# Will this change to a Trainium2 kernel pass its check?

The kernel runs 3 model parts in a row (bertl, mixerl, mpt1b) on the 8 cores of one Trainium2 chip. It is written with Tile and Bass and kept as a source tree under src/, which a build step joins into one file. The check builds it, runs it in the instruction-level simulator with the race detector on, and compares the outputs with a reference. The source before the change passes.

## The change

~~~diff
--- a/src/bertl/ffn.py
+++ b/src/bertl/ffn.py
@@ -3,11 +3,11 @@
 from src.common.ffn import down_unit, up_unit
 from src.common.tokens import OWN
 from src.common.weave import Done, Need
-def up_part(k, n, h, hid, at):
+def up_part(k, n, h, hid, at, loads=0):
     x, w = k[f"x1_all{n}"], WIDTHS[n] // OWN
     out = hid[:, h, at : at + w, :].rearrange("p i (r q) -> p r i q", q=OWN)
     rhs = lambda j: x[:, :, j, :]
-    return up_unit(k, k["w_up"], h, w * 128, rhs, K_STEPS, out, "p (r i q) -> p r i q", dict(r=8, q=OWN), k["b_up"])
+    return up_unit(k, k["w_up"], h, w * 128, rhs, K_STEPS, out, "p (r i q) -> p r i q", dict(r=8, q=OWN), k["b_up"], loads)
 def down(k, which, t, who):
     hid, part = k[f"hid_{which}"], k[f"part_{which}"]
     return down_unit(k, k["w_down"], lambda j: hid[:, j, t, :], HIDDEN_TILES, 0, part[:, t, :], who)
@@ -23,9 +23,7 @@
             for b in ("hid", "part", "rcv"):
                 k.keep(f"{b}_first", k.buf(f"{b}_first"))
         for h in range(HIDDEN_TILES):
-            yield up_part(k, n, h, k["hid_first"], at)
-            if n == 0 and h == 0:
-                yield Done("ffn_begun")
+            yield up_part(k, n, h, k["hid_first"], at, 1 if n < 2 and h else 0)
         end = at + WIDTHS[n] // OWN
         for t in range(at, end):
             yield down(k, "first", t, "vs")
--- a/src/bertl/norm_m.py
+++ b/src/bertl/norm_m.py
@@ -6,6 +6,8 @@
     n2, y0 = k.buf(f"n2_{which}"), k.keep(f"y0_{which}", k.buf(f"y0_{which}"))
     v = total.value()
     mean, rstd = norm.stats(k, v, rows, EPS)
+    if which == "first":
+        k.stream.push(4, k.last_stats)
     norm.affine(k, y0, v, mean, rstd, k["row_gm"][:rows, :], k["row_bm"][:rows, :], n2[:rows, :])
     return Step(v=4.2)
 def first(k):
--- a/src/common/ffn.py
+++ b/src/common/ffn.py
@@ -4,11 +4,12 @@
 ACT = mybir.ActivationFunctionType
 def gelu_cost(n):
     return 0.28 + n / 1200
-def up_unit(k, weight, h, n, rhs, steps, out, pattern, sizes, bias=None):
+def up_unit(k, weight, h, n, rhs, steps, out, pattern, sizes, bias=None, loads=0):
     ps = k.banks.single()
     chain(k, ps[:, :n], [(weight[:, j, h * 128 : (h + 1) * 128], rhs(j)) for j in range(steps)])
     src = ps[:, :n].rearrange(pattern, **sizes)
-    k.last_gelu = k.nc.scalar.activation(out=out, in_=src, func=ACT.Gelu_apprx_tanh, bias=0.0 if bias is None else bias[:, h : h + 1], scale=1.0)
+    gelu = k.nc.scalar.activation(out=out, in_=src, func=ACT.Gelu_apprx_tanh, bias=0.0 if bias is None else bias[:, h : h + 1], scale=1.0)
+    k.stream.push(loads, gelu)
     return Step(pe=mm(steps, n), s=gelu_cost(n), slack=gelu_cost(n))
 def down_unit(k, weight, lhs, steps, column, out, who):
     ps = k.banks.pair()
--- a/src/common/norm.py
+++ b/src/common/norm.py
@@ -7,7 +7,7 @@
     nc, n = k.nc, v.shape[1] // CHUNK
     st, mv = k.turn("bn_stats"), k.turn("bn_mv")
     for c in range(n):
-        nc.vector.bn_stats(out=st[:rows, c, :], in_=v[:, c * CHUNK : (c + 1) * CHUNK])
+        k.last_stats = nc.vector.bn_stats(out=st[:rows, c, :], in_=v[:, c * CHUNK : (c + 1) * CHUNK])
     nc.vector.bn_aggr(out=mv[:rows, 0:2], in_=st[:rows, :n, :])
     nc.vector.tensor_scalar(out=mv[:rows, 2:3], in0=mv[:rows, 1:2], scalar1=eps, scalar2=None, op0=ALU.add)
     nc.gpsimd.tensor_tensor(out=mv[:rows, 3:4], in0=mv[:rows, 2:3], in1=k.consts.minus_half[:rows, :], op=ALU.pow)
--- a/src/common/program.py
+++ b/src/common/program.py
@@ -2,16 +2,17 @@
 from src.common.arena import Arena
 from src.common.banks import Banks
 from src.common.consts import Consts
+from src.common.stream import Stream
 from src.plan import BUFFERS, MOMENTS
 class Program:
     def __init__(self, tc, ins, outs):
         self.tc, self.nc, self.ins, self.outs = tc, tc.nc, ins, outs
         self.stack = ExitStack()
-        self.kept, self.turns, self.last_send, self.last_gelu = {}, {}, None, None
+        self.kept, self.turns, self.last_send = {}, {}, None
     def __enter__(self):
         self.arena = Arena(self, BUFFERS, MOMENTS)
         self.banks = Banks(self)
-        self.consts = Consts(self)
+        self.consts, self.stream = Consts(self), Stream(self)
         return self
     def __exit__(self, *exc):
         self.stack.close()
--- a/src/common/stream.py
+++ b/src/common/stream.py
@@ -7,6 +7,14 @@
         load = (engine or k.nc.sync).dma_start(out=x.out, in_=x.in_)
         if after is not None:
             wait_for(k, load, after, "keeps the links free")
+class Stream:
+    def __init__(self, k):
+        self.k, self.queue = k, []
+    def add(self, loads):
+        self.queue += loads
+    def push(self, n, after):
+        issue(self.k, self.queue[:n], after=after)
+        del self.queue[:n]
 def by_partition(k, name, weight):
     t = k.keep(name, k.buf(name))
     return [Load(t, weight.rearrange("(p j) n -> p j n", p=128))]
--- a/src/mixerl/channel_ffn.py
+++ b/src/mixerl/channel_ffn.py
@@ -14,7 +14,7 @@
     for h in range(HIDDEN_TILES):
         out = hid[:, h, :, :].rearrange("p i (r q) -> p r i q", q=16)
         rhs = lambda j: every[:, :, j, :]
-        yield up_unit(k, k["w_cup"], h, n * 128, rhs, K_STEPS, out, "p (r i q) -> p r i q", dict(r=8, q=16), k["b_fold"])
+        yield up_unit(k, k["w_cup"], h, n * 128, rhs, K_STEPS, out, "p (r i q) -> p r i q", dict(r=8, q=16), k["b_fold"], 1 if which == "crit" else 0)
     for t in range(n):
         yield down_unit(k, k["w_cdown"], lambda j: hid[:, j, t, :], HIDDEN_TILES, 0, part[:, t, :], "vs" if which == "crit" else "ss")
         if which == "crit" or t == n - 1:
--- a/src/mixerl/channel_norm.py
+++ b/src/mixerl/channel_norm.py
@@ -10,6 +10,7 @@
     nc, x2, n = k.nc, k.keep("x2", k.buf("x2")), k.buf("nc")
     nc.vector.tensor_tensor(out=x2, in0=k["y0_first"], in1=k["deltaR"].rearrange("p r c -> p (r c)"), op=ALU.add)
     norm.normalize(k, n, x2, *norm.stats(k, x2, ROWS, EPS))
+    k.stream.push(2, k.last_stats)
     yield Step(v=4.5)
     ps = flip(k, n, ROWS)
     for name, lo, hi, copy in (("crit", 0, CRIT, nc.vector.tensor_copy), ("rest", CRIT, ROWS, nc.vector.tensor_copy)):
--- a/src/mixerl/token_mix.py
+++ b/src/mixerl/token_mix.py
@@ -13,7 +13,8 @@
     for j in range(HIDDEN_TILES):
         chain(k, ps[:, j, :], [(w_tu[:, r, j * 128 : (j + 1) * 128], hx[:, r, :]) for r in range(CORES)])
     for j in range(HIDDEN_TILES):
-        nc.scalar.activation(out=uT[:, j, :], in_=ps[:, j, :], func=ACT.Gelu_apprx_tanh, bias=k["b_tu"][:, j : j + 1], scale=1.0)
+        gelu = nc.scalar.activation(out=uT[:, j, :], in_=ps[:, j, :], func=ACT.Gelu_apprx_tanh, bias=k["b_tu"][:, j : j + 1], scale=1.0)
+    k.stream.push(2, gelu)
     yield Step(pe=mm(32, 128), s=1.4)
     acc, delta = k.banks.pair(), k.buf("delta")
     for i in range(6):
--- a/src/mpt1b/loads.py
+++ b/src/mpt1b/loads.py
@@ -1,14 +1,11 @@
-from src.common.stream import Load, issue
-def load(k, name, weight, parts):
-    view = weight.rearrange("(j p) n -> p j n", p=128)
-    step = view.shape[1] // 4
-    for n in parts:
-        t = k.keep(f"{name}{n}", k.buf(f"{name}{n}"))
-        issue(k, [Load(t, view[:, n * step : (n + 1) * step, :])], after=k.last_gelu)
-def load_up(k, parts):
-    load(k, "w_pup", k.ins["mpt1b_w_up"], parts)
-def load_down(k, parts):
-    load(k, "w_pdown", k.ins["mpt1b_w_down"], parts)
+from src.common.stream import Load
+def queue(k):
+    for name, weight in (("w_pup", k.ins["mpt1b_w_up"]), ("w_pdown", k.ins["mpt1b_w_down"])):
+        view = weight.rearrange("(j p) n -> p j n", p=128)
+        each = view.shape[1] // 8
+        for n in range(4):
+            t = k.keep(f"{name}{n}", k.buf(f"{name}{n}"))
+            k.stream.add([Load(t[:, a : a + each, :], view[:, 2 * n * each + a : 2 * n * each + a + each, :]) for a in (0, each)])
 class Quarters:
     def __init__(self, k, name, steps):
         self.parts, self.each = [k[f"{name}{n}"] for n in range(4)], steps // 4
--- a/src/schedule.py
+++ b/src/schedule.py
@@ -16,14 +16,11 @@
     yield from pnorm.lane(k)
 def side_work(k):
     yield Need("x1_0")
+    ploads.queue(k)
     yield Idle("v")
     yield mloads.prepare(k)
     yield Idle("v")
     yield fold.fold(k)
-def late_loads(k):
-    yield Need("ffn_begun")
-    ploads.load_up(k, range(4))
-    ploads.load_down(k, range(4))
 def outputs(k):
     yield Need("y0_rest")
     yield Need("n3_sent")
@@ -42,9 +39,9 @@
         bloads.load_late(k)
         mloads.load(k)
         Weaver().run([
-            spine(k), tail(k), norm_m.rest(k), channel_ffn.finish(k, "rest"), outputs(k), mlp.finish(k), mlp.lane(k),
-            late_loads(k), softmax.lane(k), scores.lane(k), oproj.lane(k, 0), oproj.lane(k, 1), channel_ffn.lane(k, "crit"),
+            spine(k), tail(k), norm_m.rest(k), channel_ffn.finish(k, "rest"), outputs(k), mlp.finish(k),
+            softmax.lane(k), scores.lane(k), oproj.lane(k, 0), oproj.lane(k, 1), channel_ffn.lane(k, "crit"),
             channel_norm.residual(k), side_work(k), bffn.lane_first(k), qkv.lane(k), bffn.lane_rest(k),
-            channel_ffn.lane(k, "rest"),
+            channel_ffn.lane(k, "rest"), mlp.lane(k),
         ])
 
~~~

## Review

The change moves the mpt1b weight loads from one burst to a queue pushed in slices. What does src/schedule.py show of the order of the lanes and of the needs around side_work and late_loads?

~~~text
$ cat -n src/schedule.py | sed -n '1,60p'
1	from concourse import mybir
2	from src.bertl import ffn as bffn, loads as bloads, norm_m, oproj, qkv, scores, softmax
3	from src.common.outputs import send_tiles
4	from src.common.warm import warm
5	from src.common.weave import Done, Idle, Need, Weaver
6	from src.mixerl import channel_ffn, channel_norm, fold, loads as mloads, token_mix, token_norm
7	from src.mpt1b import loads as ploads, mlp, norm as pnorm
8	ENGINES = {mybir.EngineType.PE, mybir.EngineType.Activation, mybir.EngineType.DVE, mybir.EngineType.SP}
9	def spine(k):
10	    yield from norm_m.first(k)
11	    yield from token_norm.lane(k)
12	    yield from token_mix.lane(k)
13	    yield from channel_norm.lane(k)
14	def tail(k):
15	    yield from channel_ffn.finish(k, "crit")
16	    yield from pnorm.lane(k)
17	def side_work(k):
18	    yield Need("x1_0")
19	    yield Idle("v")
20	    yield mloads.prepare(k)
21	    yield Idle("v")
22	    yield fold.fold(k)
23	def late_loads(k):
24	    yield Need("ffn_begun")
25	    ploads.load_up(k, range(4))
26	    ploads.load_down(k, range(4))
27	def outputs(k):
28	    yield Need("y0_rest")
29	    yield Need("n3_sent")
30	    yield Need("m_rest_sent")
31	    send_tiles(k, k.buf("y0_all_first"), k["y0_first"], k.outs[0], range(6))
32	    send_tiles(k, k.buf("y0_all_rest"), k["y0_rest"], k.outs[0], range(6, 10))
33	    yield Done("y0_out", 0, 14.0)
34	    yield Need("y1_rest")
35	    send_tiles(k, k.buf("y1_all_crit"), k["y1_crit"], k.outs[1], range(2))
36	    send_tiles(k, k.buf("y1_all_rest"), k["y1_rest"][32:, :], k.outs[1], range(2, 6))
37	    yield Done("y1_out", 0, 8.5)
38	def run(k):
39	    with k.tc.manual_schedule(engines=ENGINES):
40	        bloads.load_early(k)
41	        warm(k, 9)
42	        bloads.load_late(k)
43	        mloads.load(k)
44	        Weaver().run([
45	            spine(k), tail(k), norm_m.rest(k), channel_ffn.finish(k, "rest"), outputs(k), mlp.finish(k), mlp.lane(k),
46	            late_loads(k), softmax.lane(k), scores.lane(k), oproj.lane(k, 0), oproj.lane(k, 1), channel_ffn.lane(k, "crit"),
47	            channel_norm.residual(k), side_work(k), bffn.lane_first(k), qkv.lane(k), bffn.lane_rest(k),
48	            channel_ffn.lane(k, "rest"),
49	        ])
~~~

The lanes and their order were shown: side_work waits for x1_0, late_loads waits for ffn_begun, and mlp.lane stands seventh. How does the weaver in src/common/weave.py choose between lanes, and what happens when a needed name never arrives?

~~~text
$ cat -n src/common/weave.py | sed -n '1,80p'
1	from typing import NamedTuple
2	COLUMNS = 1900.0
3	TINY = 0.065
4	class Step(NamedTuple):
5	    pe: float = 0.0
6	    v: float = 0.0
7	    s: float = 0.0
8	    slack: float = 0.0
9	    lag: float = 0.0
10	class Need(NamedTuple):
11	    event: str
12	class Done(NamedTuple):
13	    event: str
14	    lag: float = 0.0
15	    net: float = 0.0
16	class Idle(NamedTuple):
17	    engine: str
18	def mm(n, columns):
19	    return n * max(columns / COLUMNS, TINY)
20	class Lane:
21	    def __init__(self, work):
22	        self.work, self.ready, self.need, self.last = work, 0.0, None, 0.0
23	class Weaver:
24	    def __init__(self, begin=4.5, warm=17.0, slow=1.6):
25	        self.now, self.clock, self.events, self.net = begin, {"v": begin, "s": begin}, {}, 0.0
26	        self.warm, self.slow = warm, slow
27	    def start(self, lane):
28	        if lane.need is None:
29	            return lane.ready
30	        if isinstance(lane.need, Idle):
31	            return max(lane.ready, self.clock[lane.need.engine])
32	        at = self.events.get(lane.need.event)
33	        return None if at is None else max(lane.ready, at)
34	    def step(self, lane):
35	        lane.need = None
36	        try:
37	            op = next(lane.work)
38	        except StopIteration:
39	            return False
40	        if isinstance(op, (Need, Idle)):
41	            lane.need = op
42	        elif isinstance(op, Done):
43	            at = max(self.now, lane.last)
44	            if op.net:
45	                at = self.net = max(self.net, at) + op.net
46	            self.events[op.event] = at + op.lag
47	        else:
48	            self.now += op.pe * (self.slow if self.now < self.warm else 1.0)
49	            lane.last = self.now
50	            for e, cost in (("v", op.v), ("s", op.s)):
51	                if cost:
52	                    self.clock[e] = max(self.clock[e], self.now) + cost
53	                    lane.last = max(lane.last, self.clock[e])
54	            lane.ready = max(self.now, lane.last - op.slack) + op.lag
55	        return True
56	    def run(self, works):
57	        lanes = [Lane(w) for w in works]
58	        while lanes:
59	            starts = [(self.start(x), x) for x in lanes]
60	            lane = next((x for at, x in starts if at is not None and at <= self.now), None)
61	            if lane is None:
62	                known = [at for at, _ in starts if at is not None]
63	                assert known, f"lanes wait for {[x.need for x in lanes]}"
64	                self.now = min(known)
65	            elif not self.step(lane):
66	                lanes.remove(lane)
~~~

The order of lanes is known from src/schedule.py, and mlp.lane is moved to the end by the change. What does src/mpt1b/mlp.py need before it reads the quarters of the two weights?

~~~text
$ cat -n src/mpt1b/mlp.py | sed -n '1,60p'
1	from concourse import mybir
2	from src.common.exchange import to_owners
3	from src.common.ffn import down_piece, up_unit
4	from src.common.mm import chain
5	from src.common.outputs import send_columns
6	from src.common.weave import Done, Need, Step, mm
7	from src.mpt1b.config import CHUNKS, HIDDEN_TILES, K_STEPS, ROWS, WIDTH
8	from src.mpt1b.loads import Quarters
9	def lane(k):
10	    yield Need("n3")
11	    every, hid = k["n3_all"], k.buf("hid3T")
12	    w_up, w_down = Quarters(k, "w_pup", K_STEPS), Quarters(k, "w_pdown", HIDDEN_TILES)
13	    for h in range(HIDDEN_TILES):
14	        out = hid[:, h, :, :].rearrange("p i (r q) -> p r i q", q=16)
15	        yield up_unit(k, w_up, h, 256, lambda j: every[:, :, j, :], K_STEPS, out, "p (r i q) -> p r i q", dict(r=8, q=16))
16	    part, rcv = k.buf("part3"), k.keep("rcv3", k.buf("rcv3"))
17	    for c in range(CHUNKS):
18	        for t in range(2):
19	            yield down_piece(k, w_down, lambda j: hid[:, j, t, :], HIDDEN_TILES, c * WIDTH, part[:, c, t, :], "vs"[t])
20	        to_owners(k, rcv[:, c, :, :], part[:, c, :, :], "R (S q) i c -> S (R q) i c", stream=f"rs{c % 3}", last=True, q=16)
21	        yield Done(f"p{c}", 2.6, 1.5)
22	def finish(k):
23	    for c in range(CHUNKS):
24	        yield Need(f"p{c}")
25	        ps, y2 = k.banks.single(), k.buf("y2", c)
26	        chain(k, ps[:ROWS, :], [(k.consts.pick(t, ROWS), k["rcv3"][:, c, t, :]) for t in range(2)])
27	        at = c * WIDTH % 1024
28	        k.nc.vector.tensor_tensor(out=y2, in0=ps[:ROWS, :], in1=k["y1_crit"][:ROWS, at : at + WIDTH], op=mybir.AluOpType.add)
29	        yield Step(pe=mm(2, WIDTH), v=0.7)
30	        send_columns(k, k.buf("y2_all", c), y2, k.outs[2], c * WIDTH, stream="y2")
~~~

mlp.lane needs n3 only. The buffers of the program are named in src/plan.py according to the import in the change. Where do the entries for w_pup and w_pdown lie?

~~~text
$ cat -n src/plan.py | sed -n '1,80p'
1	from src.bertl.plan import BUFFERS as BERTL
2	from src.common.arena import F32, Buf
3	from src.common.consts import WIDE
4	from src.mixerl.plan import BUFFERS as MIXERL
5	from src.mpt1b.plan import BUFFERS as MPT1B
6	MOMENTS = ("load", "proj", "att", "oproj", "ffn", "ffn5", "norm", "tok", "chan", "mffn", "p.up", "p.down", "end")
7	SHARED = {
8	    "eye": Buf((128, 128), "load", "end"),
9	    "picks": Buf((128, 2 * WIDE), "load", "end"),
10	    "ones": Buf((1, 128), "load", "end"),
11	    "eye_ones": Buf((81, 80), "load", "end"),
12	    "minus_half": Buf((128, 1), "load", "end", F32),
13	    "bn_stats": Buf((128, 2, 6), "load", "end", F32, slots=4),
14	    "bn_mv": Buf((128, 4), "load", "end", F32, slots=4),
15	}
16	BUFFERS = {**SHARED, **BERTL, **MIXERL, **MPT1B}
~~~

What moments and shapes does src/mpt1b/plan.py give to w_pup0 to w_pup3 and w_pdown0 to w_pdown3?

~~~text
$ cat -n src/mpt1b/plan.py | sed -n '1,14p'
1	from src.common.arena import Buf
2	from src.mpt1b.config import CHUNKS, ROWS, WIDTH
3	BUFFERS = {
4	    **{f"w_pup{n}": Buf((128, 4, 1024), "ffn", "end") for n in range(4)},
5	    **{f"w_pdown{n}": Buf((128, 2, 2048), "ffn5", "end") for n in range(4)},
6	    "n3": Buf((ROWS, 1024), "mffn", "mffn"),
7	    "n3T": Buf((128, 16, ROWS), "mffn", "p.up"),
8	    "n3_all": Buf((128, 8, 16, ROWS), "chan", "p.down"),
9	    "hid3T": Buf((128, 8, 2, 128), "p.up", "p.down"),
10	    "part3": Buf((128, CHUNKS, 2, WIDTH), "p.down", "end"),
11	    "rcv3": Buf((128, CHUNKS, 2, WIDTH), "mffn", "end"),
12	    "y2": Buf((ROWS, WIDTH), "p.down", "end", slots=CHUNKS),
13	    "y2_all": Buf((128, 2, WIDTH), "p.up", "end", slots=CHUNKS),
14	}
~~~

The mixerl entries of the joined plan have not been shown yet. Which buffers does src/mixerl/plan.py hold?

~~~text
$ cat -n src/mixerl/plan.py | sed -n '1,38p'
1	from src.common.arena import F32, Buf
2	from src.mixerl.config import CRIT, ROWS
3	T, C, Y = "tok", "chan", "mffn"
4	BUFFERS = {
5	    "w_tu": Buf((ROWS, 8, 512), "load", T),
6	    "w_td": Buf((128, 4, 768), "load", T),
7	    "td_raw": Buf((2, 384), "load", "ffn"),
8	    "b_td": Buf((128, 6), "load", T, F32),
9	    "row_gt": Buf((128, 1024), "load", T),
10	    "row_bt": Buf((128, 1024), "load", T),
11	    "row_bcd": Buf((128, 1024), "load", Y),
12	    "b_c16": Buf((128, 8), "load", T),
13	    "b_fold": Buf((128, 4), "load", Y, F32),
14	    "nt": Buf((ROWS, 1024), T, T, F32),
15	    "h_t": Buf((ROWS, 1024), T, C),
16	    "hx": Buf((ROWS, 8, 128), "ffn5", T),
17	    "uT": Buf((128, 4, 128), T, C),
18	    "delta": Buf((128, 6, 128), T, C),
19	    "deltaR": Buf((ROWS, 8, 128), "ffn5", C),
20	    "x2": Buf((ROWS, 1024), C, "end", F32),
21	    "nc": Buf((ROWS, 1024), C, Y),
22	    "h2T_crit": Buf((128, 8, CRIT), C, Y),
23	    "h2T_rest": Buf((128, 8, ROWS - CRIT), C, Y),
24	    "h2_crit": Buf((128, 8, 8, CRIT), T, Y),
25	    "h2_rest": Buf((128, 8, 8, ROWS - CRIT), T, Y),
26	    "w_cup": Buf((128, 8, 512), "load", Y),
27	    "w_cdown": Buf((128, 4, 1024), "load", Y),
28	    "hid2_crit": Buf((128, 4, 2, 128), C, Y),
29	    "part2_crit": Buf((128, 2, 1024), C, Y),
30	    "rcv2_crit": Buf((128, 2, 1024), C, Y),
31	    "hid2_rest": Buf((128, 4, 4, 128), Y, "p.up"),
32	    "part2_rest": Buf((128, 4, 1024), Y, "end"),
33	    "rcv2_rest": Buf((128, 4, 1024), Y, "end"),
34	    "y1_crit": Buf((CRIT, 1024), Y, "end"),
35	    "y1_rest": Buf((ROWS, 1024), Y, "end"),
36	    "y1_all_crit": Buf((CRIT, 8, 1024), "p.up", "end"),
37	    "y1_all_rest": Buf((ROWS - CRIT, 8, 1024), "p.up", "end"),
38	}
~~~

The plans give w_pup moments ffn to end and w_pdown moments ffn5 to end. Hazards to settle: slice waits, queue count, engine order. When does src/bertl/ffn.py allocate hid_first and read x1_all?

~~~text
$ cat -n src/bertl/ffn.py | sed -n '1,44p'
1	from src.bertl.config import HIDDEN_TILES, K_STEPS, WIDTHS
2	from src.common.exchange import to_owners
3	from src.common.ffn import down_unit, up_unit
4	from src.common.tokens import OWN
5	from src.common.weave import Done, Need
6	def up_part(k, n, h, hid, at):
7	    x, w = k[f"x1_all{n}"], WIDTHS[n] // OWN
8	    out = hid[:, h, at : at + w, :].rearrange("p i (r q) -> p r i q", q=OWN)
9	    rhs = lambda j: x[:, :, j, :]
10	    return up_unit(k, k["w_up"], h, w * 128, rhs, K_STEPS, out, "p (r i q) -> p r i q", dict(r=8, q=OWN), k["b_up"])
11	def down(k, which, t, who):
12	    hid, part = k[f"hid_{which}"], k[f"part_{which}"]
13	    return down_unit(k, k["w_down"], lambda j: hid[:, j, t, :], HIDDEN_TILES, 0, part[:, t, :], who)
14	def send(k, which, n, a, z):
15	    part, rcv = k[f"part_{which}"], k[f"rcv_{which}"]
16	    to_owners(k, rcv[:, a:z, :], part[:, a:z, :], "R (S q) i c -> S (R q) i c", stream=f"rs{n % 3}", q=OWN)
17	    return Done(f"b_{which}{n}", 2.6, 1.45 * (z - a))
18	def lane_first(k):
19	    at = 0
20	    for n in range(3):
21	        yield Need(f"x1_{n}")
22	        if n == 0:
23	            for b in ("hid", "part", "rcv"):
24	                k.keep(f"{b}_first", k.buf(f"{b}_first"))
25	        for h in range(HIDDEN_TILES):
26	            yield up_part(k, n, h, k["hid_first"], at)
27	            if n == 0 and h == 0:
28	                yield Done("ffn_begun")
29	        end = at + WIDTHS[n] // OWN
30	        for t in range(at, end):
31	            yield down(k, "first", t, "vs")
32	        yield send(k, "first", n, at, end)
33	        at = end
34	def lane_rest(k):
35	    yield Need("x1_3")
36	    yield Need("b_first2")
37	    for b in ("hid", "part", "rcv"):
38	        k.keep(f"{b}_rest", k.buf(f"{b}_rest"))
39	    for h in range(HIDDEN_TILES):
40	        yield up_part(k, 3, h, k["hid_rest"], 0)
41	    for t in range(4):
42	        yield down(k, "rest", t, "ss")
43	    yield Need("h2_rest")
44	    yield send(k, "rest", 0, 0, 4)
~~~

hid_first, part_first and rcv_first are made after the need of x1_0. The shapes in the plans depend on ROWS, CRIT, CHUNKS and others. Which values do the config files give?

~~~text
$ grep -rnE '^[A-Z_, ]+ = ' src
src/mpt1b/config.py:1:SPLIT = ("core_a", "core_b", "hbm")
src/mpt1b/config.py:2:SHARDS = {"mpt1b_w_up": (None, SPLIT), "mpt1b_w_down": (SPLIT, None)}
src/mpt1b/config.py:3:EPS = 1e-5
src/mpt1b/config.py:4:ROWS = 32
src/mpt1b/config.py:5:HIDDEN_TILES = 8
src/mpt1b/config.py:6:K_STEPS = 16
src/mpt1b/config.py:7:CHUNKS, WIDTH = 4, 512
src/mpt1b/plan.py:3:BUFFERS = {
src/bertl/config.py:2:SPLIT = ("core_a", "core_b", "hbm")
src/bertl/config.py:3:SHARDS = {
src/bertl/config.py:8:D = 1024
src/bertl/config.py:9:K_STEPS = D // P
src/bertl/config.py:10:HEADS = 2
src/bertl/config.py:11:HEAD = 64
src/bertl/config.py:12:SEG = 640
src/bertl/config.py:13:SEG_OWN = 5 * OWN
src/bertl/config.py:14:SCALE = 0.125
src/bertl/config.py:15:EPS = 1e-5
src/bertl/config.py:16:HIDDEN_TILES = 4
src/bertl/config.py:17:PARTS = ((0, 0, 3), (0, 3, 5), (1, 0, 1), (1, 1, 5))
src/bertl/config.py:18:WIDTHS = tuple((z - a) * OWN for _, a, z in PARTS)
src/bertl/plan.py:3:A, Z = "att", "oproj"
src/bertl/plan.py:4:BUFFERS = {
src/bertl/scores.py:4:ALU, AXIS = mybir.AluOpType, mybir.AxisListType
src/bertl/scores.py:5:HALF = SEG // 2
src/bertl/softmax.py:5:ALU, ACT = mybir.AluOpType, mybir.ActivationFunctionType
src/bertl/softmax.py:6:HALF = SEG // 2
src/bertl/qkv.py:7:ALU, ACT = mybir.AluOpType, mybir.ActivationFunctionType
src/bertl/oproj.py:9:ALU = mybir.AluOpType
src/bertl/oproj.py:10:N = SEG_OWN
src/schedule.py:8:ENGINES = {mybir.EngineType.PE, mybir.EngineType.Activation, mybir.EngineType.DVE, mybir.EngineType.SP}
src/common/tokens.py:2:P = 128
src/common/tokens.py:3:CORES = 8
src/common/tokens.py:4:OWN = P // CORES
src/common/tokens.py:5:TILES = ((1, 2), (257, 2), (0, 2), (256, 2), (512, 1), (640, 1), (768, 1), (896, 1), (1024, 1), (1152, 1))
src/common/tokens.py:6:SEG_TILES = ((0, 1, 2, 3, 4), (5, 6, 7, 8, 9))
src/common/tokens.py:7:GROUP = [list(range(CORES))]
src/common/norm.py:3:ALU = mybir.AluOpType
src/common/norm.py:4:CHUNK = 512
src/common/norm.py:5:STATS = 1.7
(73 lines in all)
~~~

The configs gave 4 hidden tiles for bertl and 8 for mpt1b. How are streams, last and last_send used in src/common/exchange.py, and which engine sends?

~~~text
$ cat -n src/common/exchange.py | sed -n '1,35p'
1	from contextlib import nullcontext
2	from concourse import mybir
3	from src.common.routes import ARMS, engines_from, rank_of, route
4	from src.common.tokens import CORES, GROUP
5	POOL = mybir.EngineType.Pool
6	RING = 16
7	def _in_order(k):
8	    return k.tc.issue_after(k.last_send) if k.last_send is not None else nullcontext()
9	def _sems(k):
10	    return RING if k.last_send is None else 2
11	def _send(k, dst, src, stream, last, **word):
12	    with k.tc.collective(replica_groups=GROUP, shared_outs=[dst], sems=_sems(k), stream=stream) as cc:
13	        arrived, read = cc.sems[:2]
14	        with _in_order(k):
15	            inc = cc.remote_dma_broadcast_einops(dst, src, remote_sem=arrived, local_sem=read, **word)
16	        k.last_send = cc.last_trigger.ins
17	        cc.wait_inc(arrived, inc, acquire=[dst])
18	        cc.wait_inc(read, k.nc.gpsimd.remote_dma_broadcast_local_sem_inc, acquire_for_writing=[src], block_collective=last)
19	def to_owners(k, dst, src, pattern, stream="main", last=False, **sizes):
20	    _send(k, dst, src, stream, last, rearrange=pattern, sizes=sizes or None)
21	def to_all(k, dst, src, pattern="R p f -> S p R f", stream="main", last=False, **sizes):
22	    _send(k, dst, src, stream, last, repeat=pattern, sizes=sizes or None)
23	def to_first(k, every, mine, stream, last=False):
24	    rows, (_, slots, _) = mine.shape[0], every.shape
25	    b = CORES // slots
26	    with k.tc.collective(replica_groups=GROUP, shared_outs=[every], sems=2, stream=stream, alternate_barrier_sems=True) as cc:
27	        arrived, read = cc.sems
28	        for arm in k.tc.SwitchCoreId([POOL], n=ARMS):
29	            r = rank_of(arm)
30	            pid, routing_id, mask = route(arm, 0)
31	            there = every[r % b * rows : (r % b + 1) * rows, r // b, :]
32	            cc.remote_dma(there, mine, remote_sem=arrived, pid=pid, routing_id=routing_id, dma_engine_mask=mask, local_sem=read)
33	            cc.wait_inc(read, mask.bit_count(), acquire_for_writing=[mine], block_collective=last)
34	            if r == 0:
35	                cc.wait_inc(arrived, sum(engines_from(arm, x) for x in range(CORES)), acquire=[every])
~~~

The change asks for one load for each of the four crit hidden tiles. When does src/mixerl/channel_ffn.py run crit and rest, and what do they need and announce?

~~~text
$ cat -n src/mixerl/channel_ffn.py | sed -n '1,38p'
1	from concourse import mybir
2	from src.common.exchange import to_owners
3	from src.common.ffn import down_unit, up_unit
4	from src.common.reduce import OwnerSum
5	from src.common.weave import Done, Need, Step
6	from src.mixerl.config import CRIT, HIDDEN_TILES, K_STEPS, ROWS
7	TILES = {"crit": (0, 2), "rest": (2, 6)}
8	def lane(k, which):
9	    yield Need(f"h2_{which}")
10	    a, z = TILES[which]
11	    n = z - a
12	    hid, part, rcv = (k.keep(f"{b}_{which}", k.buf(f"{b}_{which}")) for b in ("hid2", "part2", "rcv2"))
13	    every = k[f"h2_{which}"]
14	    for h in range(HIDDEN_TILES):
15	        out = hid[:, h, :, :].rearrange("p i (r q) -> p r i q", q=16)
16	        rhs = lambda j: every[:, :, j, :]
17	        yield up_unit(k, k["w_cup"], h, n * 128, rhs, K_STEPS, out, "p (r i q) -> p r i q", dict(r=8, q=16), k["b_fold"])
18	    for t in range(n):
19	        yield down_unit(k, k["w_cdown"], lambda j: hid[:, j, t, :], HIDDEN_TILES, 0, part[:, t, :], "vs" if which == "crit" else "ss")
20	        if which == "crit" or t == n - 1:
21	            lo = t if which == "crit" else 0
22	            to_owners(k, rcv[:, lo : t + 1, :], part[:, lo : t + 1, :], "R (S q) i c -> S (R q) i c", stream=f"rs{t % 3}", q=16)
23	            yield Done(f"m_{which}{t}", 2.3, 1.5 * (t + 1 - lo))
24	    yield Done(f"m_{which}_sent")
25	def finish(k, which):
26	    a, z = TILES[which]
27	    lo, hi = (0, CRIT) if which == "crit" else (CRIT, ROWS)
28	    yield Need("x2")
29	    yield Need(f"m_{which}{0 if which == 'crit' else z - a - 1}")
30	    rcv, total = k[f"rcv2_{which}"], OwnerSum(k, hi, z - a)
31	    for t in range(z - a):
32	        if which == "crit":
33	            yield Need(f"m_{which}{t}")
34	        yield total.add_tile(lo // 16 + t, rcv[:, t, :])
35	    y1 = k.keep(f"y1_{which}", k.buf(f"y1_{which}"))
36	    k.nc.vector.tensor_tensor(out=y1, in0=total.value(), in1=k["x2"][:hi, :], op=mybir.AluOpType.add)
37	    yield Step(v=1.3)
38	    yield Done(f"y1_{which}")
~~~

Explicit load waits go through wait_for. Which lines of src set explicit waits, use last_gelu or last_send, issue loads, or use the sync engine?

~~~text
$ grep -rnE 'wait_for|last_gelu|last_send|nc\.sync|issue\(|add_dep|dma_start|wait_ge' src
src/mpt1b/loads.py:7:        issue(k, [Load(t, view[:, n * step : (n + 1) * step, :])], after=k.last_gelu)
src/bertl/inputs.py:12:    issue(k, [Load(k["x1"][:, a:z, :], view[:, a:z, :]) for a, z in ((0, 2), (2, 5))])
src/bertl/loads.py:11:    issue(k, x[:2] + wq + x[2:4] + wk + x[4:] + wv)
src/bertl/loads.py:19:    issue(k, by_rows(k, "w_o", w["bertl_w_o"], 2))
src/bertl/loads.py:24:        issue(k, rows + [Load(t[SEG_OWN : SEG_OWN + 1, :], w["bertl_b_o"][:].partition_broadcast(1))], nc.gpsimd)
src/bertl/loads.py:25:    issue(k, by_rows(k, "w_up", w["bertl_w_up"]) + by_rows(k, "w_down", w["bertl_w_down"]))
src/common/outputs.py:10:                k.nc.sync.dma_start(out=out, in_=rows)
src/common/stream.py:1:from src.common.order import wait_for
src/common/stream.py:5:def issue(k, loads, engine=None, after=None):
src/common/stream.py:7:        load = (engine or k.nc.sync).dma_start(out=x.out, in_=x.in_)
src/common/stream.py:9:            wait_for(k, load, after, "keeps the links free")
src/common/order.py:2:def wait_for(k, later, earlier, reason):
src/common/rows.py:5:        issue(k, [Load(t[:parts, :], v[:].partition_broadcast(parts))])
src/common/columns.py:12:        issue(k, loads, engine)
src/common/ffn.py:11:    k.last_gelu = k.nc.scalar.activation(out=out, in_=src, func=ACT.Gelu_apprx_tanh, bias=0.0 if bias is None else bias[:, h : h + 1], scale=1.0)
src/common/exchange.py:8:    return k.tc.issue_after(k.last_send) if k.last_send is not None else nullcontext()
src/common/exchange.py:10:    return RING if k.last_send is None else 2
src/common/exchange.py:16:        k.last_send = cc.last_trigger.ins
src/common/program.py:10:        self.kept, self.turns, self.last_send, self.last_gelu = {}, {}, None, None
src/mixerl/loads.py:10:    issue(k, [Load(tu[i * OWN : (i + 1) * OWN, :, :], tile_rows(view, i).rearrange("(r q) d -> q r d", q=OWN)) for i in range(6)])
src/mixerl/loads.py:11:    issue(k, by_rows(k, "w_td", w["mixerl_w_td0"]))
src/mixerl/loads.py:13:    issue(k, [Load(raw[:, :256], vec[:512].rearrange("(r q) -> r q", r=2)), Load(raw[:, 256:], vec[512:].rearrange("(r q) -> r q", r=2))])
src/mixerl/loads.py:15:    issue(k, by_rows(k, "w_cup", w["mixerl_w_c0up"]) + by_rows(k, "w_cdown", w["mixerl_w_c0down"]))
~~~

The greps show sync in issue's default and outputs.py line 10. All sixteen slices must be queued out before mlp reads them, and n3 comes from src/mpt1b/norm.py. Which needs stand before n3 there, so that the four crit steps have been emitted first?

~~~text
$ cat -n src/mpt1b/norm.py | sed -n '1,20p'
1	from concourse import mybir
2	from src.common import norm
3	from src.common.exchange import to_all
4	from src.common.flip import flip
5	from src.common.weave import Done, Need, Step
6	from src.mpt1b.config import EPS, ROWS
7	def lane(k):
8	    yield Need("y1_crit")
9	    nc, v, n3, n3T = k.nc, k["y1_crit"][:ROWS, :], k.buf("n3"), k.buf("n3T")
10	    norm.normalize(k, n3, v, *norm.stats(k, v, ROWS, EPS))
11	    yield Step(v=3.2)
12	    ps = flip(k, n3, ROWS)
13	    for g in range(2):
14	        gain = k["g_p"][:, 8 * g : 8 * g + 8].unsqueeze(2).broadcast_to([128, 8, ROWS])
15	        nc.vector.tensor_tensor(out=n3T[:, 8 * g : 8 * g + 8, :], in0=ps, in1=gain, op=mybir.AluOpType.mult)
16	    yield Step(pe=0.4, v=0.8)
17	    every = k.keep("n3_all", k.buf("n3_all"))
18	    to_all(k, every.rearrange("p r j t -> p r (j t)"), n3T.rearrange("p j t -> p (j t)"), stream="n3")
19	    yield Done("n3_sent")
20	    yield Done("n3", 2.3, 5.7)
~~~

pnorm needs y1_crit, whose finish needs m_crit0 and m_crit1, so all four crit steps come before n3. A doubt is the send order after mlp.lane moves.

## Verdict

1. The change cuts eight weight loads into sixteen slices, queues them at x1_0, pushes them behind gelus and bn_stats, and puts mlp.lane last.
2. Count: up_part pushes 3 + 3, norm_m.first 4, token_mix 2, channel_norm 2, crit 4, together 18, against 16 slices. side_work stands before bffn.lane_first, so the queue is filled before the first push. mlp needs n3, pnorm needs y1_crit, and finish needs m_crit0 and m_crit1 (channel_ffn.py 30 to 33). Closed.
3. Slices: K_STEPS 16 gives 2 rows per slice and HIDDEN_TILES 8 gives 1; both halves fill each tile. Closed.
4. Blocked SP, the heaviest risk: each slice waits for an instruction emitted earlier. Sync issue sites are stream.py 7 and outputs.py 10, and outputs needs n3_sent. Exchanges leave from Pool. No circle was found.
5. Send order: mlp's sends carry last=True and now likely come later than those of rest. Not traced to the end, weighed as low.

Forecast: passes.

## The check

~~~text
tile_stack_bertl_mixerl_mpt1b.py: 46 modules, 1164 lines
Relative error of output 0 in the simulator: 3.813e-03
Relative error of output 1 in the simulator: 5.069e-03
Relative error of output 2 in the simulator: 5.780e-03
1 passed
~~~

## What the pass rests on

The changed kernel passed, with all three outputs within 5.8e-03. Its safety seems to rest on the count of pushes that empties the queue of sixteen slices before mlp reads. Which push sites does the changed src hold, and with what counts?

~~~text
$ grep -rnE 'stream\.push|loads=0|1 if |def push|queue\(' src
src/mpt1b/loads.py:2:def queue(k):
src/bertl/norm_m.py:10:        k.stream.push(4, k.last_stats)
src/bertl/ffn.py:6:def up_part(k, n, h, hid, at, loads=0):
src/bertl/ffn.py:26:            yield up_part(k, n, h, k["hid_first"], at, 1 if n < 2 and h else 0)
src/schedule.py:19:    ploads.queue(k)
src/common/stream.py:15:    def push(self, n, after):
src/common/ffn.py:7:def up_unit(k, weight, h, n, rhs, steps, out, pattern, sizes, bias=None, loads=0):
src/common/ffn.py:12:    k.stream.push(loads, gelu)
src/mixerl/channel_ffn.py:17:        yield up_unit(k, k["w_cup"], h, n * 128, rhs, K_STEPS, out, "p (r i q) -> p r i q", dict(r=8, q=16), k["b_fold"], 1 if which == "crit" else 0)
src/mixerl/channel_norm.py:13:    k.stream.push(2, k.last_stats)
src/mixerl/token_mix.py:17:    k.stream.push(2, gelu)
~~~

A patch that leaves the last slices unpushed would have mlp read bytes that no load filled. Which messages in lib/concourse speak of a tile that is read without a write?

~~~text
$ grep -rnE 'never written|before (it is|it was|being|any) writ|not been written|without a write|unwritten|uninitialized|potentially conflicting' lib/concourse
(library or docs, not printed)
~~~

The grep over src showed the push sites: 6 from ffn.py, 4 from norm_m.py, 2 from token_mix.py, 2 from channel_norm.py and 4 from crit, which is 18 against 16 slices; lib has a check on reads of unwritten bytes, named in bass_interp_rust.pyi. Does the kernel fail when crit pushes one slice instead of four?

The safety rests on the count: the pushes emitted before mlp.lane reads must empty the queue of 16 slices. The sites before crit give 6 + 4 + 2 + 2 = 14, so the crit steps have to give at least two. With one push at h == 0, 15 slices are issued and the last half of w_pdown3 stays in the queue without any message from the queue. The down matmuls of mlp then read bytes of w_pdown3 that no load filled, and the simulator's check on reads should stop there.

~~~diff
--- a/src/mixerl/channel_ffn.py
+++ b/src/mixerl/channel_ffn.py
@@ -14,7 +14,7 @@
     for h in range(HIDDEN_TILES):
         out = hid[:, h, :, :].rearrange("p i (r q) -> p r i q", q=16)
         rhs = lambda j: every[:, :, j, :]
-        yield up_unit(k, k["w_cup"], h, n * 128, rhs, K_STEPS, out, "p (r i q) -> p r i q", dict(r=8, q=16), k["b_fold"], 1 if which == "crit" else 0)
+        yield up_unit(k, k["w_cup"], h, n * 128, rhs, K_STEPS, out, "p (r i q) -> p r i q", dict(r=8, q=16), k["b_fold"], 1 if which == "crit" and h == 0 else 0)
     for t in range(n):
         yield down_unit(k, k["w_cdown"], lambda j: hid[:, j, t, :], HIDDEN_TILES, 0, part[:, t, :], "vs" if which == "crit" else "ss")
         if which == "crit" or t == n - 1:
~~~

Bad read: the build likely succeeds and the simulator stops at a matmul of down_piece that reads the second half of w_pdown3, bytes that are uninitialized or were last written through another tensor.

~~~text
tile_stack_bertl_mixerl_mpt1b.py: 46 modules, 1164 lines
E   concourse.bass_interp.WorkerFailure: Worker process crashed during simulation: 1 (exit code 1), 2 (exit code 1), 3 (exit code 1), 4 (exit code 1), 5 (exit code 1), 6 (exit code 1), 7 (exit code 1), 8 (exit code 1)
E   Worker 1 raised RuntimeError: Attempt to read data for sbuf tensor w_pdown3_83_1008 (id: 88) accessed memory that's potentially conflicting with
E     - w_k_10_126 (debug: Some(OpDebugInfo(OpDebugInfoData { op_name: None, tensorizer_id: None, filename: Some("tile_stack_bertl_mixerl_mpt1b.py"), lineno: Some(48), bass_funcname: Some("common_arena__Arena.tile"), kernel_name: Some("test_tile_stack_bertl_mixerl_mpt1b:timed_kernel"), 
E     - n1_63_921 (debug: Some(OpDebugInfo(OpDebugInfoData { op_name: None, tensorizer_id: None, filename: Some("tile_stack_bertl_mixerl_mpt1b.py"), lineno: Some(48), bass_funcname: Some("common_arena__Arena.tile"), kernel_name: Some("test_tile_stack_bertl_mixerl_mpt1b:timed_kernel"), 
E    [len(self.mem_ids) = 154]
E   caused by RuntimeError: in instruction I-2247: OpDebugInfo(OpDebugInfoData { op_name: None, tensorizer_id: None, filename: Some("tile_stack_bertl_mixerl_mpt1b.py"), lineno: Some(479), bass_funcname: Some("common_mm__chain"), kernel_name: Some("test_tile_stack_bertl_mixerl_mpt1b:timed_kernel"), 
E   (The other workers' errors are in this exception's `raised`, and on stderr.)
1 failed
~~~

## Why

In the changed kernel, src/mpt1b/loads.py puts sixteen slices of w_pup0 to w_pup3 and w_pdown0 to w_pdown3 into the queue of Stream, the second half of w_pdown3 last. The push calls ask for 6 slices in bertl/ffn.py, 4 in norm_m.py, 2 in token_mix.py, 2 in channel_norm.py and 4 in the crit steps of channel_ffn.py: 18 for 16. With one crit slice instead of four, 15 were issued, and the simulator stopped at a read of w_pdown3 in common_mm__chain, naming w_k and n1 as potentially conflicting. That bears out the count; the runs do not isolate the waits on gelu and bn_stats or the move of mlp.lane. In these runs, mlp held where the loads issued for its weights filled all of w_pup and w_pdown, and failed where one slice stayed unloaded.

Read before the verdict: src/schedule.py:1-60, src/common/weave.py:1-80, src/mpt1b/mlp.py:1-60, src/plan.py:1-80, src/mpt1b/plan.py:1-14, src/mixerl/plan.py:1-38, src/bertl/ffn.py:1-44, src/common/exchange.py:1-35, src/mixerl/channel_ffn.py:1-38, src/mpt1b/norm.py:1-20.
